# Will this change to a Trainium2 kernel pass its check?

The kernel runs 3 model parts in a row (ditl, mixerb, mamba370) on the 8 cores of one Trainium2 chip. It is written with Tile and Bass and kept as a source tree under src/, which a build step joins into one file. The check builds it, runs it in the instruction-level simulator with the race detector on, and compares the outputs with a reference. The source before the change passes.

## The change

~~~diff
--- a/src/common/memory_map.py
+++ b/src/common/memory_map.py
@@ -124,14 +124,17 @@
 _put("rst2", [128, 32], F32, "msum", "msum")
 _put("tmp2", [128, 8, 32], F32, "msum", "msum")
 _put("y2", [128, 8, 32], BF16, "msum", "end")
-_put("y2_rows", [128, 2, 1024], BF16, "end", "end", at=BUFFERS["w_o"][0])
+for _n in ("00", "01", "10", "11"):
+    _put("y2_rows" + _n, [128, 512], BF16, "end", "end", at=BUFFERS["w_o"][0] if _n == "00" else None)
 _put("mod_all_a", [128, 8, 16], F32, "boot", "end", at=166_400)
 _put("mod_all_b", [128, 8, 32], F32, "boot", "end")
 for _h in "ba":
     _put("mix_all_" + _h, [128, 8, 32], BF16, "boot", "end")
     _put("h2_all_" + _h, [128, 8, 8, 32], BF16, "boot", "end")
     _put("part_all_" + _h, [128, 8, 8, 32], BF16, "boot", "end")
-    _put("y0_all_" + _h, [128, 8, 8, 32], BF16, "boot", "end")
+_put("y0_all_a", [128, 8, 8, 32], BF16, "boot", "end")
+_put("y0_all_b", [128, 8, 6, 32], BF16, "boot", "end")
+_put("y0_rest_b", [128, 8, 2, 32], BF16, "boot", "end")
 _put("stat_all", [1, 2, 8, 32], F32, "boot", "end")
 _put("rms_all", [1, 1, 8, 32], F32, "boot", "end")
 _put("partm_all", [128, 8, 6, 32], BF16, "boot", "end")
--- a/src/common/mlp.py
+++ b/src/common/mlp.py
@@ -18,26 +18,26 @@
         last = max(m for m in range(len(made)) if banks[m] // 2 == pair)
         sec.free(made[last], prog.banks.pair(pair))
     return made
-def down_parts(prog, sec, w, hid, part, made, banks, whole=None, free=()):
+def down_parts(prog, sec, w, hid, part, made, groups, whole=None, free=()):
     nc, pe, act, dve = prog.nc, prog.pe, prog.act, prog.dve
-    tiles, last = part.shape[2], hid.shape[1] - 1
+    last = hid.shape[1] - 1
     for m in range(last + 1):
         pe.after(made[m] if made else None)
-        for i in range(tiles // 2):
+        for i, (bank, tiles) in enumerate(groups):
             if m == 0 and i < len(free):
                 pe.after(free[i])
-            out = prog.banks.f32(banks[i])
-            for ft in (2 * i, 2 * i + 1):
-                inst = nc.tensor.matmul(out[:, ft % 2 * N : (ft % 2 + 1) * N], w[:, m, ft * 128 : (ft + 1) * 128], hid[:, m, :],
-                                        start=m == 0 and ft % 2 == 0, stop=m == last, skip_group_check=True)
+            out = prog.banks.f32(bank)
+            for k, ft in enumerate(tiles):
+                inst = nc.tensor.matmul(out[:, k * N : (k + 1) * N], w[:, m, ft * 128 : (ft + 1) * 128], hid[:, m, :],
+                                        start=m == 0 and k == 0, stop=m == last, skip_group_check=True)
             if m < last:
                 continue
             ready = pe.up(inst)
-            src = out[:, 0 : 2 * N].rearrange("p (f r t) -> p f r t", f=2, r=8)
-            dst = part[:, :, 2 * i : 2 * i + 2, :].rearrange("p r f t -> p f r t")
+            src = out[:, 0 : len(tiles) * N].rearrange("p (f r t) -> p f r t", f=len(tiles), r=8)
+            dst = part[:, :, tiles[0] : tiles[-1] + 1, :].rearrange("p r f t -> p f r t")
             lane = (dve, act)[i % 2]
             lane.after(ready)
             lane.up(nc.vector.tensor_copy(dst, src) if lane is dve else nc.scalar.copy(dst, src))
-            sec.hold(lane, prog.banks.pair(banks[i] // 2), whole or part)
+            sec.hold(lane, prog.banks.pair(bank // 2), whole or part)
     sec.hold(pe, w, hid)
 
--- a/src/common/names.py
+++ b/src/common/names.py
@@ -3,7 +3,7 @@
     "mix_b": "mix_all_b", "mix_a": "mix_all_a",
     "h2_b": "h2_all_b", "h2_a": "h2_all_a",
     "part_b": "part_all_b", "part_a": "part_all_a",
-    "y0_b": "y0_all_b", "y0_a": "y0_all_a",
+    "y0_b": "y0_all_b", "y0_rest": "y0_rest_b", "y0_a": "y0_all_a",
     "stat0": "stat_all", "partm0": "partm_all", "x2": "x2_all",
     "stat1": "stat_all", "partm1": "partm_all", "y1": "y1_all",
     "rms": "rms_all", "partu": "partu_all", "y2": "h2_all_a",
--- a/src/common/store.py
+++ b/src/common/store.py
@@ -1,21 +1,29 @@
-def turn_tile(prog, bank, every, j, tiles):
-    for ft in range(tiles):
+def turn_tile(prog, bank, parts, j):
+    for i, (every, ft) in enumerate((p, ft) for p in parts for ft in range(p.shape[2])):
         for q in range(4):
-            inst = prog.nc.tensor.transpose(bank[32 * q : 32 * q + 32, ft * 128 : (ft + 1) * 128], every[:, 4 * j + q, ft, :], prog.sb("ident")[:])
+            inst = prog.nc.tensor.transpose(bank[32 * q : 32 * q + 32, i * 128 : (i + 1) * 128], every[:, 4 * j + q, ft, :], prog.sb("ident")[:])
     return inst
-def turn_rows(prog, sec, every, tiles, rows, banks, lanes):
+def turn_rows(prog, sec, parts, rows, banks, lanes):
     nc, pe = prog.nc, prog.pe
-    copied = []
+    width = rows.shape[2]
     for j in range(2):
         bank = prog.banks.b16(banks[j])
-        m = pe.up(turn_tile(prog, bank, every, j, tiles))
-        lane, src = lanes[j], bank[:, 0 : tiles * 128]
+        m = pe.up(turn_tile(prog, bank, parts, j))
+        lane, src = lanes[j], bank[:, 0:width]
         lane.after(m)
         m = lane.up(nc.vector.tensor_copy(rows[:, j, :], src) if lane is prog.dve else nc.scalar.copy(rows[:, j, :], src))
         sec.free(m, rows, prog.banks.pair(banks[j] // 2))
-        copied.append(m)
-    sec.hold(pe, every, prog.sb("ident"))
-    return copied
+    sec.hold(pe, prog.sb("ident"), *parts)
+def turn_columns(prog, sec, every, j, half, rows, bank, lane):
+    nc, pe, out = prog.nc, prog.pe, prog.banks.b16(bank)
+    for ft in range(4):
+        for q in range(4):
+            inst = nc.tensor.transpose(out[32 * q : 32 * q + 32, ft * 128 : (ft + 1) * 128], every[:, 4 * j + q, 4 * half + ft, :], prog.sb("ident")[:])
+    m = pe.up(inst)
+    sec.free(m, every, prog.sb("ident"))
+    lane.after(m)
+    m = lane.up(nc.vector.tensor_copy(rows[:], out[:, 0:512]) if lane is prog.dve else nc.scalar.copy(rows[:], out[:, 0:512]))
+    sec.free(m, rows, prog.banks.pair(bank // 2))
 def rows_out(prog, out, first, rows):
     dst = out[first : first + 256, :].rearrange("(j p) f -> p j f", p=128)
     prog.nc.sync.dma_start(out=dst, in_=rows[:])
--- a/src/ditl/attention.py
+++ b/src/ditl/attention.py
@@ -1,4 +1,3 @@
-from src.common import warm
 from src.common.softmax import exponentials, row_max
 from src.ditl import mix, mod, own, qkv
 UNITS = [(qt, head) for qt in (2, 3, 0, 1) for head in (0, 1)]
@@ -11,7 +10,7 @@
     st, ident = sb("stat2"), sb("ident")
     exp, turned, copied, valued = {}, {}, {}, {}
     with prog.section("attention") as sec:
-        sec.hold(pe, sb("qT"), sb("kT"), sb("val"), ident, sb("zeros"))
+        sec.hold(pe, sb("qT"), sb("kT"), sb("val"), ident)
         sec.hold(dve, st)
         mixed = mix.Mixer(prog, sec, UNITS)
         for u in range(DEPTH):
@@ -46,7 +45,6 @@
     rows = slice(64 * head, 64 * head + 64)
     scores, neg_max = prog.banks.f32(S_BANKS[u % 3]), st[:, NEG_MAX + u : NEG_MAX + u + 1]
     pe.after(exp.get(u - 3))
-    warm.fill(prog, scores, 1 if u < DEPTH else 2)
     m = pe.up(nc.tensor.matmul(scores, sb("qT")[rows, qt * 128 : (qt + 1) * 128], sb("kT")[rows, :], start=True, stop=True))
     m = row_max(prog, scores, neg_max, m)
     act.after(turned.get(u - 4))
--- a/src/ditl/ffn.py
+++ b/src/ditl/ffn.py
@@ -4,13 +4,13 @@
 from src.common.elementwise import along
 from src.ditl.config import B_UP, FT, OWN
 ALU = mybir.AluOpType
-UP_BANKS, DOWN_BANKS = (0, 1, 2, 3), (4, 5, 6, 7)
+UP_BANKS, DOWN = (0, 1, 2, 3), ((4, (0, 1)), (5, (2, 3)), (6, (4, 5)), (7, (6, 7)))
 def up(prog, half):
     sb, h2, hid = prog.sb, prog.sb("h2_all_" + half), prog.sb("hid_" + half)
     with prog.section("ffn_up_" + half) as sec:
         tables.load(prog, "gelu")
         if half == "b":
-            warm.keep(prog, sec, DOWN_BANKS[0], 10)
+            warm.keep(prog, sec, DOWN[0][0], 10)
         up_gelu(prog, sec, sb("w_up"), [h2[:, :, ft, :] for ft in range(FT)], hid, sb("col_a")[:, B_UP : B_UP + 4], UP_BANKS)
         if half == "a":
             tables.load(prog, "exp")
@@ -20,7 +20,7 @@
     nc, sb, pool = prog.nc, prog.sb, prog.pool
     hid, x1 = sb("hid_" + half), sb("x1_" + half)
     with prog.section("ffn_down_" + half) as sec:
-        down_parts(prog, sec, sb("w_dn"), hid, sb("part_" + half), None, DOWN_BANKS)
+        down_parts(prog, sec, sb("w_dn"), hid, sb("part_" + half), None, DOWN)
         m = pool.up(nc.gpsimd.tensor_tensor(x1[:], x1[:], along(sb("gated")[:, 1, :], OWN), ALU.add))
         sec.free(m, x1, sb("gated"))
 
--- a/src/ditl/output.py
+++ b/src/ditl/output.py
@@ -1,9 +1,9 @@
 from src.common.store import rows_out, turn_rows
-from src.ditl.config import FT
 BANKS = (6, 7)
 def store(prog, half):
     rows = prog.sb("y0_rows_" + half)
     with prog.section("y0_rows_" + half) as sec:
-        turn_rows(prog, sec, prog.sb("y0_all_" + half), FT, rows, BANKS, (prog.act, prog.dve))
+        parts = [prog.sb(n) for n in (("y0_all_b", "y0_rest_b") if half == "b" else ("y0_all_a",))]
+        turn_rows(prog, sec, parts, rows, BANKS, (prog.act, prog.dve))
     rows_out(prog, prog.outs[0], 256 if half == "b" else 0, rows)
 
--- a/src/mamba370/config.py
+++ b/src/mamba370/config.py
@@ -13,7 +13,7 @@
 U_BANKS = (3, 4, 5, 6)
 GATE_BANK = 7
 CONV_BANKS = (0, 1, 4, 5)
-RUN_BANK, DECAY_BANKS, LINK_BANK, TURN_BANK, MIX_BANKS = 1, (2, 3), 6, 4, (0, 1)
-OUT_BANKS, SS_BANK, SUM_BANK = (2, 3, 5, 7), 6, 2
+RUN_BANK, DECAY_BANKS, LINK_BANK, TURN_BANK, MIX_BANKS = 6, (2, 3), 6, 4, (0, 1)
+OUT, SS_BANK, SUM_BANK = ((2, (0, 1)), (3, (2, 3)), (5, (4, 5)), (7, (6, 7))), 6, 2
 WARM_BANK = 4
 
--- a/src/mamba370/decay.py
+++ b/src/mamba370/decay.py
@@ -1,34 +1,31 @@
 from concourse import mybir
 from src.mamba370.config import A_LOG, DECAY_BANKS, DT_BANK, DT_BIAS, HEADS, RUN_BANK
 ALU, ACTF = mybir.AluOpType, mybir.ActivationFunctionType
-def dt(prog, sec, ready):
+def exponent(prog, sec, *ready):
     nc, sb, act, dve = prog.nc, prog.sb, prog.act, prog.dve
-    pre, low, dts, a, parts, rate = (sb(n) for n in ("dt_pre", "dt_low", "dt", "a", "a_parts", "rate"))
-    src, heads = prog.banks.f32(DT_BANK), sb("heads")
-    rated = act.up(nc.scalar.activation(rate[:], heads[:, A_LOG : A_LOG + HEADS], ACTF.Exp))
+    pre, low, src, heads = sb("dt_pre"), sb("dt_low"), prog.banks.f32(DT_BANK), sb("heads")
+    act.up(nc.scalar.activation(sb("rate")[:], heads[:, A_LOG : A_LOG + HEADS], ACTF.Exp))
     dve.after(*ready)
     for j in range(2):
         m = dve.up(nc.vector.scalar_tensor_tensor(pre[:, j, :], src[:, j * HEADS : (j + 1) * HEADS], sb("tok")[:, j : j + 1],
                                                   heads[:, DT_BIAS : DT_BIAS + HEADS], ALU.mult, ALU.add))
-    read = m
     dve.after(m)
-    m = dve.up(nc.vector.tensor_scalar(low[:], pre[:], -1.0, None, ALU.mult))
-    dve.after(m)
+    dve.after(dve.up(nc.vector.tensor_scalar(low[:], pre[:], -1.0, None, ALU.mult)))
     m = dve.up(nc.vector.tensor_tensor(low[:], low[:], pre[:], ALU.min))
     act.after(m)
     act.after(act.up(nc.scalar.activation(low[:], low[:], ACTF.Exp)))
-    m = act.up(nc.scalar.activation(low[:], low[:], ACTF.Ln, bias=1.0))
-    dve.after(m)
-    m_dt = dve.up(nc.vector.scalar_tensor_tensor(dts[:], pre[:], 0.0, low[:], ALU.max, ALU.add))
-    dve.after(m_dt, rated)
-    m = dve.up(nc.vector.scalar_tensor_tensor(a[:], dts[:], -1.0, rate[:].unsqueeze(1).to_broadcast([128, 2, HEADS]), ALU.mult, ALU.mult))
-    dve.after(m)
-    m = dve.up(nc.vector.tensor_copy(parts[:, 0], a[:]))
-    dve.after(m)
-    m = dve.up(nc.vector.tensor_tensor(parts[:, 1], a[:], parts[:, 0], ALU.subtract))
     sec.hold(act, heads)
     sec.hold(dve, heads)
-    return m_dt, m, read
+    return act.up(nc.scalar.activation(low[:], low[:], ACTF.Ln, bias=1.0))
+def dt(prog, softplus):
+    nc, sb, dve = prog.nc, prog.sb, prog.dve
+    dts, a, parts = sb("dt"), sb("a"), sb("a_parts")
+    dve.after(softplus)
+    m_dt = dve.up(nc.vector.scalar_tensor_tensor(dts[:], sb("dt_pre")[:], 0.0, sb("dt_low")[:], ALU.max, ALU.add))
+    dve.after(m_dt)
+    dve.after(dve.up(nc.vector.scalar_tensor_tensor(a[:], dts[:], -1.0, sb("rate")[:].unsqueeze(1).to_broadcast([128, 2, HEADS]), ALU.mult, ALU.mult)))
+    dve.after(dve.up(nc.vector.tensor_copy(parts[:, 0], a[:])))
+    return m_dt, dve.up(nc.vector.tensor_tensor(parts[:, 1], a[:], parts[:, 0], ALU.subtract))
 def runs(prog, sec, ready, bank_free):
     nc, sb, pe, dve = prog.nc, prog.sb, prog.pe, prog.dve
     parts, step, out = sb("a_parts"), sb("steps"), prog.banks.f32(RUN_BANK)
--- a/src/mamba370/layer.py
+++ b/src/mamba370/layer.py
@@ -8,18 +8,22 @@
         warm.keep(prog, sec, GATE_BANK, 20)
         m_rst, m_tok = norm.roots(prog, sec)
         m_dt = proj.dt(prog, sec)
-        u = {tile: proj.u_tile(prog, tile) for tile in (GET, PUT, VAL, VAL + 1)}
+        u = {GET: proj.u_tile(prog, GET), PUT: proj.u_tile(prog, PUT)}
+        softplus = decay.exponent(prog, sec, m_dt, m_tok)
+        tables.load(prog, "silu")
+        ub = {GET: proj.scale_u(prog, GET, u[GET], m_rst), PUT: proj.scale_u(prog, PUT, u[PUT])}
+        silu = {}
+        for tile, other in ((GET, VAL), (PUT, VAL + 1)):
+            u[other] = proj.u_tile(prog, other)
+            silu[tile] = conv.silu(prog, tile, conv.convolve(prog, tile, (ub[tile], m_rst)))
         gates = proj.gates(prog)
-        m_dt, m_parts, dt_read = decay.dt(prog, sec, (m_dt, m_tok))
-        tables.load(prog, "silu")
-        ub = {GET: proj.scale_u(prog, GET, u[GET], m_rst)}
-        m_neg = decay.runs(prog, sec, m_parts, m_tok)
-        ub |= {tile: proj.scale_u(prog, tile, u[tile]) for tile in (PUT, VAL, VAL + 1)}
+        m_dt, m_parts = decay.dt(prog, softplus)
+        ub |= {tile: proj.scale_u(prog, tile, u[tile]) for tile in (VAL, VAL + 1)}
+        for tile in (VAL, VAL + 1):
+            silu[tile] = conv.silu(prog, tile, conv.convolve(prog, tile, (ub[tile],)))
+        m_neg = decay.runs(prog, sec, m_parts, ub[VAL + 1])
         gu = proj.scale_gates(prog, gates)
-        free = {GET: m_rst, PUT: m_neg, VAL: ub[PUT], VAL + 1: ub[VAL]}
-        silu = {}
-        for tile in (GET, PUT, VAL, VAL + 1):
-            silu[tile] = conv.silu(prog, tile, conv.convolve(prog, tile, (ub[tile], free[tile])))
+        dt_read = softplus
         spread = [decay.spread(prog, sec, 0, dt_read), decay.spread(prog, sec, 1, ub[GET])]
         linked = mixing.link(prog, sec, silu[GET], silu[PUT], ub[VAL + 1])
         m_vdt = mixing.values(prog, sec, m_dt, silu[VAL], silu[VAL + 1])
--- a/src/mamba370/out.py
+++ b/src/mamba370/out.py
@@ -4,13 +4,13 @@
 from src.common.mlp import down_parts
 from src.common.norms import inverse_root
 from src.common.partials import add_up
-from src.mamba370.config import EPS, FT, OUT_BANKS, OWN, SS_BANK, SUM_BANK, T, WARM_BANK
+from src.mamba370.config import EPS, FT, OUT, OWN, SS_BANK, SUM_BANK, T, WARM_BANK
 ALU = mybir.AluOpType
 CHANNELS = 2048
 def parts(prog, sec, gated, squares):
     nc, sb, pe, act = prog.nc, prog.sb, prog.pe, prog.act
     part, ss = sb("partu"), prog.banks.f32(SS_BANK)[:, 0:T]
-    down_parts(prog, sec, sb("w_om"), sb("m2g"), part[:, :, 0:FT, :], gated, OUT_BANKS, part)
+    down_parts(prog, sec, sb("w_om"), sb("m2g"), part[:, :, 0:FT, :], gated, OUT, part)
     pe.after(squares[-1])
     for i in range(2):
         inst = nc.tensor.matmul(ss, sb("ones")[:], sb("sqm")[:, i, :], start=i == 0, stop=i == 1)
--- a/src/mamba370/output.py
+++ b/src/mamba370/output.py
@@ -1,9 +1,12 @@
-from src.common.store import rows_out, turn_rows
-from src.mamba370.config import FT
-BANKS = (0, 7)
+from src.common.store import turn_columns
+BANKS = ((0, 3), (5, 7))
 def store(prog):
-    rows = prog.sb("y2_rows")
-    with prog.section("y2_rows") as sec:
-        turn_rows(prog, sec, prog.sb("h2_all_a"), FT, rows, BANKS, (prog.act, prog.dve))
-    rows_out(prog, prog.outs[2], 0, rows)
+    every = prog.sb("h2_all_a")
+    for j in range(2):
+        for half in range(2):
+            rows = prog.sb(f"y2_rows{j}{half}")
+            with prog.section(f"y2_rows{j}{half}") as sec:
+                turn_columns(prog, sec, every, j, half, rows, BANKS[j][half], (prog.dve, prog.act)[half])
+            queue = (prog.nc.sync, prog.nc.scalar)[half]
+            queue.dma_start(out=prog.outs[2][j * 128 : (j + 1) * 128, half * 512 : (half + 1) * 512], in_=rows[:])
 
--- a/src/mixerb/channel_mix.py
+++ b/src/mixerb/channel_mix.py
@@ -1,12 +1,12 @@
 from src.common import tables
 from src.common.mlp import down_parts, up_gelu
-from src.mixerb.config import B_UP, DOWN_BANKS, FT, UP_BANKS
+from src.mixerb.config import B_UP, DOWN, FT, UP_BANKS
 def run(prog, sec, block, ready, copied):
     sb = prog.sb
     hc, hid = sb("hc"), sb("hidm")
     bias = sb("col_b")[:, B_UP[block] : B_UP[block] + 3]
     made = up_gelu(prog, sec, sb(f"cu{block}"), [hc[:, ft, :] for ft in range(FT)], hid, bias, UP_BANKS, ready, (None, None, copied[0]))
-    down_parts(prog, sec, sb(f"cd{block}"), hid, sb(f"partm{block}"), made, DOWN_BANKS, free=(copied[0], copied[1]))
+    down_parts(prog, sec, sb(f"cd{block}"), hid, sb(f"partm{block}"), made, DOWN, free=(copied[0], copied[1], None, made[0]))
     tables.load(prog, "exp")
     sec.hold(prog.pe, hc)
     sec.hold(prog.act, sb("col_b"), hid)
--- a/src/mixerb/config.py
+++ b/src/mixerb/config.py
@@ -11,5 +11,6 @@
 ENTER_BANKS = (0, 3)
 WARM_ROWS = 0
 WARM_BANK = 4
-UP_BANKS, DOWN_BANKS, SUM_BANK = (4, 5, 6), (7, 0, 1), 2
+UP_BANKS, SUM_BANK = (4, 5, 6), 2
+DOWN = ((7, (0, 1)), (0, (2, 3)), (1, (4,)), (4, (5,)))
 
--- a/src/mixerb/output.py
+++ b/src/mixerb/output.py
@@ -1,8 +1,8 @@
 from src.common.store import rows_out, turn_rows
-from src.mixerb.config import FT, ROW_BANKS
+from src.mixerb.config import ROW_BANKS
 def store(prog):
     rows = prog.sb("y1_rows")
     with prog.section("y1_rows") as sec:
-        turn_rows(prog, sec, prog.sb("y1_all"), FT, rows, ROW_BANKS, (prog.act, prog.dve))
+        turn_rows(prog, sec, [prog.sb("y1_all")], rows, ROW_BANKS, (prog.act, prog.dve))
     rows_out(prog, prog.outs[1], 0, rows)
 
--- a/src/mixerb/rows.py
+++ b/src/mixerb/rows.py
@@ -9,11 +9,11 @@
     nc, sb, pe, act, dve = prog.nc, prog.sb, prog.pe, prog.act, prog.dve
     st, h, xn, gain = sb("row_stats"), sb("ht"), sb("xn"), sb(f"g_t{block}")
     tables.load(prog, "gelu")
-    warm.keep(prog, sec, WARM_ROWS, 16 if block else 6)
+    if block:
+        warm.keep(prog, sec, WARM_ROWS, 16)
     counted = columns(prog, sec)
     x = [prog.banks.b16(b)[:, 0:D] for b in ROW_BANKS]
-    turned = [pe.up(turn_tile(prog, prog.banks.b16(ROW_BANKS[j]), every, j, FT)) for j in range(2)]
-    warm.keep(prog, sec, WARM_ROWS, 5)
+    turned = [pe.up(turn_tile(prog, prog.banks.b16(ROW_BANKS[j]), [every], j)) for j in range(2)]
     dve.after(counted)
     shifted = dve.up(nc.vector.scalar_tensor_tensor(st[:, SHIFT : SHIFT + 2], st[:, MEAN : MEAN + 2], -1.0, st[:, RSTD : RSTD + 2], ALU.mult, ALU.mult))
     dve.after(turned[0])
--- a/src/mixerb/token_mix.py
+++ b/src/mixerb/token_mix.py
@@ -13,17 +13,16 @@
         for n in range(2):
             b = B_T[block] + n * HALF
             nc.tensor.matmul(banks.wide(m, HALF)[:, n, :], w1[:, block, m * 128 : (m + 1) * 128], line[0:1, b : b + HALF], start=True, stop=False)
-    for j in range(2):
-        pe.after(ready[j])
-        for m in range(3):
+    for m in range(3):
+        for j in range(2):
+            pe.after(ready[j] if m == 0 else None)
             for n in range(2):
                 inst = nc.tensor.matmul(banks.wide(m, HALF)[:, n, :], tu[:, j, m * 128 : (m + 1) * 128], h[:, j, n * HALF : (n + 1) * HALF],
                                         start=False, stop=j == 1)
-            if j:
-                act.after(pe.up(inst))
-                b = B_TU[block] + m
-                made.append(act.up(nc.scalar.activation(u[:, m, :].rearrange("p (n f) -> p n f", n=2), banks.wide(m, HALF), ACTF.Gelu_apprx_tanh,
-                                                        bias=sb("col_b")[:, b : b + 1])))
+        act.after(pe.up(inst))
+        b = B_TU[block] + m
+        made.append(act.up(nc.scalar.activation(u[:, m, :].rearrange("p (n f) -> p n f", n=2), banks.wide(m, HALF), ACTF.Gelu_apprx_tanh,
+                                                bias=sb("col_b")[:, b : b + 1])))
     tables.load(prog, "exp")
     sec.hold(act, sb("col_b"), u)
     parts = [(j, n, banks.wide(X1_PAIRS[j], HALF)[:, n, :]) for j in range(2) for n in range(2)]
--- a/src/schedule.py
+++ b/src/schedule.py
@@ -56,23 +56,24 @@
     for half in "ba":
         proj.project(prog, half)
         exchange.gather("h2_" + half, sb("h2_" + half))
-    prog.stream.run("loads_block0", mixerb_loads.block(prog, 0), after=sb("h2_all_a"))
+    consts.columns(prog, "b", 7)
     ffn.up(prog, "b")
     ffn.down(prog, "b")
     exchange.scatter("part_b", sb("part_b"))
+    prog.stream.run("loads_block0", mixerb_loads.block(prog, 0), after=sb("part_all_b"))
     ffn.up(prog, "a")
     finish.finish(prog, "b")
-    exchange.gather("y0_b", sb("y0_b"))
+    exchange.gather("y0_b", sb("y0_b")[:, 0:6, :])
     enter.stats(prog, 0, sb("y0_b"))
     exchange.gather_rows("stat0", sb("stat_row"))
+    token_mix.sums_of_up(prog, 0)
     ffn.down(prog, "a")
     exchange.let_pass("y0_all_b")
+    exchange.gather("y0_rest", sb("y0_b")[:, 6:8, :])
     exchange.scatter("part_a", sb("part_a"))
 def mixer(prog):
     sb, exchange = prog.sb, prog.exchange
     load_later(prog)
-    consts.columns(prog, "b", 7)
-    token_mix.sums_of_up(prog, 0)
     block.run(prog, 0, sb("y0_all_b"))
     exchange.scatter("partm0", sb("partm0"))
     finish.finish(prog, "a")
~~~

## Review

The diff moves RUN_BANK from 1 to 6, the number LINK_BANK already has in src/mamba370/config.py, and drops m_tok as the bank_free argument of decay.runs. Which lines use RUN_BANK, LINK_BANK, U_BANKS, CONV_BANKS and the other mamba370 banks?

~~~text
$ grep -rnE '(RUN|LINK|TURN|GATE|DT|SS|SUM|WARM)_BANK\b|(U|CONV|DECAY|MIX)_BANKS|bank_free' src/mamba370
src/mamba370/mixing.py:3:from src.mamba370.config import GET, HEADS, LINK_BANK, MIX_BANKS, PUT, T, TURN_BANK, VAL
src/mamba370/mixing.py:7:    uc, out = sb("uc"), prog.banks.f32(LINK_BANK)
src/mamba370/mixing.py:15:    uc, bank = sb("uc"), prog.banks.b16(TURN_BANK)
src/mamba370/mixing.py:34:        nc.tensor.matmul(prog.banks.f32(MIX_BANKS[i])[:, 0:T], sb("diag")[:, 16 + i, :], sb("uc")[:, VAL + i, :], start=True, stop=True)
src/mamba370/mixing.py:37:    out, vdt, lf = prog.banks.f32(MIX_BANKS[i]), sb("vdt"), sb("lf")
src/mamba370/mixing.py:48:    m = dve.up(nc.vector.tensor_tensor(m2[:, i, :], prog.banks.f32(MIX_BANKS[i])[:, 0:T], sb("sg")[:, i, :], ALU.mult))
src/mamba370/proj.py:3:from src.mamba370.config import DT_BANK, GATE_BANK, HEADS, KT, T, U_BANKS, W_DT, W_GATE, W_U
src/mamba370/proj.py:7:    y, w, out = sb("y1_all"), sb("w_in"), prog.banks.f32(DT_BANK)
src/mamba370/proj.py:21:    return channels(prog, prog.banks.f32(U_BANKS[tile])[:, 0:T], W_U[tile])
src/mamba370/proj.py:23:    out = prog.banks.f32(GATE_BANK)
src/mamba370/proj.py:30:    return dve.up(nc.vector.tensor_tensor(sb("ub")[:, tile, 3 : 3 + T], prog.banks.f32(U_BANKS[tile])[:, 0:T], sb("rst")[:], ALU.mult))
src/mamba370/proj.py:34:    src = prog.banks.f32(GATE_BANK)[:, 0 : 2 * T].rearrange("p (i t) -> p i t", i=2)
src/mamba370/config.py:12:ENTER_BANK, DT_BANK = 0, 2
src/mamba370/config.py:13:U_BANKS = (3, 4, 5, 6)
src/mamba370/config.py:14:GATE_BANK = 7
src/mamba370/config.py:15:CONV_BANKS = (0, 1, 4, 5)
src/mamba370/config.py:16:RUN_BANK, DECAY_BANKS, LINK_BANK, TURN_BANK, MIX_BANKS = 1, (2, 3), 6, 4, (0, 1)
src/mamba370/config.py:17:OUT_BANKS, SS_BANK, SUM_BANK = (2, 3, 5, 7), 6, 2
src/mamba370/config.py:18:WARM_BANK = 4
src/mamba370/layer.py:3:from src.mamba370.config import GATE_BANK, GET, G_O, HEADS, PUT, VAL
src/mamba370/layer.py:8:        warm.keep(prog, sec, GATE_BANK, 20)
src/mamba370/layer.py:35:        warm.keep(prog, sec, GATE_BANK, 4)
src/mamba370/decay.py:2:from src.mamba370.config import A_LOG, DECAY_BANKS, DT_BANK, DT_BIAS, HEADS, RUN_BANK
src/mamba370/decay.py:7:    src, heads = prog.banks.f32(DT_BANK), sb("heads")
src/mamba370/decay.py:32:def runs(prog, sec, ready, bank_free):
src/mamba370/decay.py:34:    parts, step, out = sb("a_parts"), sb("steps"), prog.banks.f32(RUN_BANK)
src/mamba370/decay.py:36:    pe.after(ready, bank_free)
src/mamba370/decay.py:47:def spread(prog, sec, head, bank_free):
src/mamba370/decay.py:49:    parts, step, out = sb("a_parts"), sb("steps"), prog.banks.f32(DECAY_BANKS[head % 2])
src/mamba370/decay.py:51:    pe.after(bank_free)
src/mamba370/decay.py:61:    src, out, neg = prog.banks.f32(DECAY_BANKS[head % 2]), sb("fade"), sb("neg_run")
src/mamba370/conv.py:2:from src.mamba370.config import CONV_BANKS, T
src/mamba370/conv.py:6:    out = prog.banks.f32(CONV_BANKS[tile])[:, 0:T]
src/mamba370/conv.py:14:    return act.up(nc.scalar.activation(sb("uc")[:, tile, :], prog.banks.f32(CONV_BANKS[tile])[:, 0:T], ACTF.Silu))
src/mamba370/out.py:7:from src.mamba370.config import EPS, FT, OUT_BANKS, OWN, SS_BANK, SUM_BANK, T, WARM_BANK
src/mamba370/out.py:12:    part, ss = sb("partu"), prog.banks.f32(SS_BANK)[:, 0:T]
src/mamba370/out.py:25:    bank = prog.banks.f32(SUM_BANK)
src/mamba370/out.py:27:        warm.keep(prog, sec, WARM_BANK, 18)
src/mamba370/out.py:36:        sec.hold(dve, y2, y1, rst, tmp, prog.banks.pair(SUM_BANK // 2))
~~~

The grep answered it: only decay.py in src/mamba370 uses RUN_BANK, only mixing.py uses LINK_BANK, and U_BANKS[3] is also 6. From decay.py line 36 in that result: what does decay.runs write into bank 6, which engine reads it back, and does its returned mark stand after that read?

~~~text
$ cat -n src/mamba370/decay.py | sed -n '1,75p'
1	from concourse import mybir
2	from src.mamba370.config import A_LOG, DECAY_BANKS, DT_BANK, DT_BIAS, HEADS, RUN_BANK
3	ALU, ACTF = mybir.AluOpType, mybir.ActivationFunctionType
4	def dt(prog, sec, ready):
5	    nc, sb, act, dve = prog.nc, prog.sb, prog.act, prog.dve
6	    pre, low, dts, a, parts, rate = (sb(n) for n in ("dt_pre", "dt_low", "dt", "a", "a_parts", "rate"))
7	    src, heads = prog.banks.f32(DT_BANK), sb("heads")
8	    rated = act.up(nc.scalar.activation(rate[:], heads[:, A_LOG : A_LOG + HEADS], ACTF.Exp))
9	    dve.after(*ready)
10	    for j in range(2):
11	        m = dve.up(nc.vector.scalar_tensor_tensor(pre[:, j, :], src[:, j * HEADS : (j + 1) * HEADS], sb("tok")[:, j : j + 1],
12	                                                  heads[:, DT_BIAS : DT_BIAS + HEADS], ALU.mult, ALU.add))
13	    read = m
14	    dve.after(m)
15	    m = dve.up(nc.vector.tensor_scalar(low[:], pre[:], -1.0, None, ALU.mult))
16	    dve.after(m)
17	    m = dve.up(nc.vector.tensor_tensor(low[:], low[:], pre[:], ALU.min))
18	    act.after(m)
19	    act.after(act.up(nc.scalar.activation(low[:], low[:], ACTF.Exp)))
20	    m = act.up(nc.scalar.activation(low[:], low[:], ACTF.Ln, bias=1.0))
21	    dve.after(m)
22	    m_dt = dve.up(nc.vector.scalar_tensor_tensor(dts[:], pre[:], 0.0, low[:], ALU.max, ALU.add))
23	    dve.after(m_dt, rated)
24	    m = dve.up(nc.vector.scalar_tensor_tensor(a[:], dts[:], -1.0, rate[:].unsqueeze(1).to_broadcast([128, 2, HEADS]), ALU.mult, ALU.mult))
25	    dve.after(m)
26	    m = dve.up(nc.vector.tensor_copy(parts[:, 0], a[:]))
27	    dve.after(m)
28	    m = dve.up(nc.vector.tensor_tensor(parts[:, 1], a[:], parts[:, 0], ALU.subtract))
29	    sec.hold(act, heads)
30	    sec.hold(dve, heads)
31	    return m_dt, m, read
32	def runs(prog, sec, ready, bank_free):
33	    nc, sb, pe, dve = prog.nc, prog.sb, prog.pe, prog.dve
34	    parts, step, out = sb("a_parts"), sb("steps"), prog.banks.f32(RUN_BANK)
35	    tri, ones = step[:, 0:128], step[:, 128:256]
36	    pe.after(ready, bank_free)
37	    for j, terms in enumerate((((tri, 0),), ((ones, 0), (tri, 1)))):
38	        n = 0
39	        for mat, tile in terms:
40	            for p in range(2):
41	                inst = nc.tensor.matmul(out[:, j * HEADS : (j + 1) * HEADS], mat, parts[:, p, tile, :], start=n == 0, stop=n == 2 * len(terms) - 1)
42	                n += 1
43	    m = pe.up(inst)
44	    sec.hold(pe, parts, step)
45	    dve.after(m)
46	    return dve.up(nc.vector.tensor_scalar(sb("neg_run")[:].rearrange("p j h -> p (j h)"), out[:, 0 : 2 * HEADS], -1.0, None, ALU.mult))
47	def spread(prog, sec, head, bank_free):
48	    nc, sb, pe = prog.nc, prog.sb, prog.pe
49	    parts, step, out = sb("a_parts"), sb("steps"), prog.banks.f32(DECAY_BANKS[head % 2])
50	    tri2 = step[:, 0:128].unsqueeze(1).to_broadcast([128, 2, 128])
51	    pe.after(bank_free)
52	    nc.tensor.matmul(out[:, 0:384], sb("ident")[:], sb("mask3")[:], start=True, stop=False)
53	    for p in range(2):
54	        nc.tensor.matmul(out[:, 0:384], parts[:, p, 0, head : head + 1].to_broadcast([128, 128]), step[:], start=False, stop=False)
55	        inst = nc.tensor.matmul(out[:, 128:384].rearrange("p (b t) -> p b t", b=2), parts[:, p, 1, head : head + 1].to_broadcast([128, 128]), tri2,
56	                                start=False, stop=p == 1)
57	    sec.hold(pe, sb("mask3"), sb("ident"))
58	    return pe.up(inst)
59	def fade(prog, head, *ready):
60	    nc, sb, act = prog.nc, prog.sb, prog.act
61	    src, out, neg = prog.banks.f32(DECAY_BANKS[head % 2]), sb("fade"), sb("neg_run")
62	    act.after(*ready)
63	    for j, cols in enumerate((slice(0, 256), slice(256, 384))):
64	        m = act.up(nc.scalar.activation(out[:, head, cols], src[:, cols], ACTF.Exp, bias=neg[:, j, head : head + 1]))
65	    return m
~~~

From mixing.py line 7 of the grep, LINK_BANK is written by mixing.link, which the diff's layer.py gives ub[VAL + 1] and not m_neg. Which mark does mixing.link wait for before its first write of bank 6?

~~~text
$ cat -n src/mamba370/mixing.py | sed -n '1,60p'
1	from concourse import mybir
2	from src.common.elementwise import along
3	from src.mamba370.config import GET, HEADS, LINK_BANK, MIX_BANKS, PUT, T, TURN_BANK, VAL
4	ALU, ACTF = mybir.AluOpType, mybir.ActivationFunctionType
5	def link(prog, sec, *ready):
6	    nc, sb, pe, dve = prog.nc, prog.sb, prog.pe, prog.dve
7	    uc, out = sb("uc"), prog.banks.f32(LINK_BANK)
8	    pe.after(*ready)
9	    nc.tensor.matmul(out[:, 0:T], uc[:, PUT, 0:128], uc[:, GET, :], start=True, stop=True)
10	    m = pe.up(nc.tensor.matmul(out[:, T : T + 128], uc[:, PUT, 128:256], uc[:, GET, 128:256], start=True, stop=True))
11	    dve.after(m)
12	    return dve.up(nc.vector.tensor_copy(sb("link")[:], out[:, 0:384]))
13	def values(prog, sec, m_dt, *ready):
14	    nc, sb, pe, dve = prog.nc, prog.sb, prog.pe, prog.dve
15	    uc, bank = sb("uc"), prog.banks.b16(TURN_BANK)
16	    pe.after(*ready)
17	    for j in range(2):
18	        for i in range(2):
19	            inst = nc.tensor.transpose(bank[:, j * 256 + i * 128 : j * 256 + (i + 1) * 128], uc[:, VAL + i, j * 128 : (j + 1) * 128], sb("ident")[:])
20	    m = pe.up(inst)
21	    dve.after(m, m_dt)
22	    for j in range(2):
23	        src = bank[:, j * 256 : (j + 1) * 256].rearrange("p (h e) -> p h e", h=HEADS)
24	        dst = sb("vdt")[:, j, :].rearrange("p (h e) -> p h e", h=HEADS)
25	        m = dve.up(nc.vector.tensor_tensor(dst, src, along(sb("dt")[:, j, :], 64), ALU.mult))
26	    return m
27	def weights(prog, head, *ready):
28	    nc, sb, dve = prog.nc, prog.sb, prog.dve
29	    dve.after(*ready)
30	    return dve.up(nc.vector.tensor_tensor(sb("lf")[:, head, :], sb("fade")[:, head, :], sb("link")[:], ALU.mult))
31	def skips(prog):
32	    nc, sb = prog.nc, prog.sb
33	    for i in range(2):
34	        nc.tensor.matmul(prog.banks.f32(MIX_BANKS[i])[:, 0:T], sb("diag")[:, 16 + i, :], sb("uc")[:, VAL + i, :], start=True, stop=True)
35	def heads(prog, i, *ready):
36	    nc, sb, pe = prog.nc, prog.sb, prog.pe
37	    out, vdt, lf = prog.banks.f32(MIX_BANKS[i]), sb("vdt"), sb("lf")
38	    pe.after(*ready)
39	    for h in (2 * i, 2 * i + 1):
40	        rows = slice(64 * (h % 2), 64 * (h % 2) + 64)
41	        nc.tensor.matmul(out[rows, 0:T], vdt[:, 0, h * 64 : (h + 1) * 64], lf[:, h, 0:T], start=False, stop=False, skip_group_check=True)
42	        inst = nc.tensor.matmul(out[rows, 128:T], vdt[:, 1, h * 64 : (h + 1) * 64], lf[:, h, T:384], start=False, stop=True, skip_group_check=True)
43	    return pe.up(inst)
44	def gate(prog, i, g_o, *ready):
45	    nc, sb, act, dve = prog.nc, prog.sb, prog.act, prog.dve
46	    m2 = sb("m2")
47	    dve.after(*ready)
48	    m = dve.up(nc.vector.tensor_tensor(m2[:, i, :], prog.banks.f32(MIX_BANKS[i])[:, 0:T], sb("sg")[:, i, :], ALU.mult))
49	    act.after(m)
50	    squared = act.up(nc.scalar.activation(sb("sqm")[:, i, :], m2[:, i, :], ACTF.Square))
51	    dve.after(m)
52	    return dve.up(nc.vector.tensor_scalar(sb("m2g")[:, i, :], m2[:, i, :], g_o, None, ALU.mult)), squared
~~~

decay.py lines 41 to 46 answered it: PE writes bank 6 and the mark returned follows the DVE read into neg_run. mixing.py lines 8 to 12 show link waiting on its ready marks alone before overwriting columns 0 to T of bank 6, with no m_neg among them in the diff. What stands between these calls on PE in layer.py, and where is m_neg waited for?

~~~text
$ cat -n src/mamba370/layer.py | sed -n '1,60p'
1	from src.common import tables, warm
2	from src.mamba370 import conv, decay, mixing, norm, out, proj
3	from src.mamba370.config import GATE_BANK, GET, G_O, HEADS, PUT, VAL
4	def run(prog):
5	    sb = prog.sb
6	    act, dve = prog.act, prog.dve
7	    with prog.section("mamba") as sec:
8	        warm.keep(prog, sec, GATE_BANK, 20)
9	        m_rst, m_tok = norm.roots(prog, sec)
10	        m_dt = proj.dt(prog, sec)
11	        u = {tile: proj.u_tile(prog, tile) for tile in (GET, PUT, VAL, VAL + 1)}
12	        gates = proj.gates(prog)
13	        m_dt, m_parts, dt_read = decay.dt(prog, sec, (m_dt, m_tok))
14	        tables.load(prog, "silu")
15	        ub = {GET: proj.scale_u(prog, GET, u[GET], m_rst)}
16	        m_neg = decay.runs(prog, sec, m_parts, m_tok)
17	        ub |= {tile: proj.scale_u(prog, tile, u[tile]) for tile in (PUT, VAL, VAL + 1)}
18	        gu = proj.scale_gates(prog, gates)
19	        free = {GET: m_rst, PUT: m_neg, VAL: ub[PUT], VAL + 1: ub[VAL]}
20	        silu = {}
21	        for tile in (GET, PUT, VAL, VAL + 1):
22	            silu[tile] = conv.silu(prog, tile, conv.convolve(prog, tile, (ub[tile], free[tile])))
23	        spread = [decay.spread(prog, sec, 0, dt_read), decay.spread(prog, sec, 1, ub[GET])]
24	        linked = mixing.link(prog, sec, silu[GET], silu[PUT], ub[VAL + 1])
25	        m_vdt = mixing.values(prog, sec, m_dt, silu[VAL], silu[VAL + 1])
26	        mixing.skips(prog)
27	        m_sg = conv.silu_gates(prog, gu)
28	        tables.load(prog, "exp")
29	        fades = [decay.fade(prog, h, spread[h], m_neg) for h in (0, 1)]
30	        for h in (2, 3):
31	            spread.append(decay.spread(prog, sec, h, fades[h - 2]))
32	            fades.append(decay.fade(prog, h, spread[h]))
33	        lf = [mixing.weights(prog, h, fades[h], linked) for h in range(HEADS)]
34	        prog.pe.after(gu)
35	        warm.keep(prog, sec, GATE_BANK, 4)
36	        gated, squares = [], []
37	        for i in range(2):
38	            m = mixing.heads(prog, i, lf[2 * i + 1], m_vdt)
39	            g, s = mixing.gate(prog, i, sb("col_b")[:, G_O + i : G_O + i + 1], m, m_sg)
40	            gated.append(g)
41	            squares.append(s)
42	        out.parts(prog, sec, gated, squares)
43	        tables.load(prog, "exp")
44	        work = [sb(n) for n in ("rst", "tok", "ub", "gu", "uc", "sg", "dt_pre", "dt_low", "dt", "a", "a_parts", "rate", "neg_run",
45	                                "fade", "link", "lf", "vdt", "m2", "m2g", "sqm", "diag", "col_b", "ident")]
46	        for lane in prog.lanes:
47	            sec.hold(lane, *work)
48	        for lane in (act, dve):
49	            sec.hold(lane, *prog.banks.pairs)
~~~

layer.py answered it: line 29 passes m_neg to decay.fade on ACT, old line 19 passed it to convolve PUT on PE, and the diff drops that one. So hazard one is bank 6 between neg_run and link. Hazards two to four: y0_rest counts, bank 4 in DOWN, and moved sums_of_up and loads. Where are after, up, hold, free, sections, col_b and sums defined?

~~~text
$ grep -rnE 'def (after|up|hold|free|section|f32|pair|columns|sums_of_up|let_pass|gather|scatter|convolve|fill|keep)\b|y0_all_|let_pass|"col_b"|"sums|"zeros"' src
src/ditl/output.py:7:        turn_rows(prog, sec, prog.sb("y0_all_" + half), FT, rows, BANKS, (prog.act, prog.dve))
src/ditl/attention.py:14:        sec.hold(pe, sb("qT"), sb("kT"), sb("val"), ident, sb("zeros"))
src/ditl/ffn.py:8:def up(prog, half):
src/mixerb/sums.py:9:    x1, parts, bias = sb("x1m"), sb("partm_all"), sb("col_b")[:, B_DN[block] : B_DN[block] + FT]
src/mixerb/sums.py:21:        sec.free(m, out, prog.banks.pair(SUM_BANK // 2), sb("col_b"))
src/mixerb/rows.py:31:def columns(prog, sec):
src/mixerb/channel_norm.py:9:    x1, xc, hc, st, col = sb("x1m"), sb("xc"), sb("hc"), sb("stat3"), sb("col_b")
src/mixerb/channel_mix.py:7:    bias = sb("col_b")[:, B_UP[block] : B_UP[block] + 3]
src/mixerb/channel_mix.py:12:    sec.hold(prog.act, sb("col_b"), hid)
src/mixerb/token_mix.py:26:                                                        bias=sb("col_b")[:, b : b + 1])))
src/mixerb/token_mix.py:28:    sec.hold(act, sb("col_b"), u)
src/mixerb/token_mix.py:46:def sums_of_up(prog, block):
src/schedule.py:41:    prog.stream.run("loads_later", loads, after=prog.sb("y0_all_b"))
src/schedule.py:69:    exchange.let_pass("y0_all_b")
src/schedule.py:76:    block.run(prog, 0, sb("y0_all_b"))
src/schedule.py:85:    exchange.let_pass("x2_all")
src/common/warm.py:1:def fill(prog, out, n):
src/common/warm.py:3:        inst = prog.nc.tensor.matmul(out, prog.sb("ident")[:], prog.sb("zeros")[:], start=True, stop=True)
src/common/warm.py:5:def keep(prog, sec, bank, n):
src/common/warm.py:7:    sec.free(prog.pe.up(inst), prog.sb("zeros"), prog.sb("ident"), prog.banks.pair(bank // 2))
src/common/banks.py:7:    def pair(self, i):
src/common/banks.py:9:    def f32(self, bank):
src/common/names.py:6:    "y0_b": "y0_all_b", "y0_a": "y0_all_a",
src/common/lanes.py:7:    def up(self, inst):
src/common/lanes.py:11:    def after(self, *marks):
src/common/lanes.py:24:    def free(self, mark, *tensors):
src/common/lanes.py:26:    def hold(self, lane, *tensors):
src/common/memory_map.py:16:_put("zeros", [128, 512], BF16, "boot", "end")
src/common/memory_map.py:35:_put("col_b", [128, 74], F32, "boot", "end")
src/common/memory_map.py:134:    _put("y0_all_" + _h, [128, 8, 8, 32], BF16, "boot", "end")
src/common/consts.py:16:        m = pool.up(nc.gpsimd.memset(sb("zeros")[:], 0.0))
src/common/consts.py:17:        sec.free(m, sb("zeros"))
src/common/consts.py:37:def columns(prog, name, bank, table=None):
src/common/exchange.py:15:    def gather(self, name, mine):
src/common/exchange.py:18:    def scatter(self, name, mine):
src/common/exchange.py:23:    def let_pass(self, buffer):
src/common/program.py:20:    def section(self, name):
src/mamba370/norm.py:13:    nc, dve, w, col = prog.nc, prog.dve, prog.sb("w_in"), prog.sb("col_b")
src/mamba370/layer.py:39:            g, s = mixing.gate(prog, i, sb("col_b")[:, G_O + i : G_O + i + 1], m, m_sg)
src/mamba370/layer.py:45:                                "fade", "link", "lf", "vdt", "m2", "m2g", "sqm", "diag", "col_b", "ident")]
(42 lines in all)
~~~

The grep placed after, up, hold and free in src/common/lanes.py lines 7 to 26, col_b and zeros in memory_map.py at boot to end, and the exchange calls in exchange.py lines 15 to 23. Does lanes.py make a lane wait only on the marks it is handed, so that an unlisted mark such as m_neg stays unwaited by PE?

~~~text
$ cat -n src/common/lanes.py | sed -n '1,60p'
1	from concourse import mybir
2	ENGINES = ("pe", "act", "dve", "pool")
3	class Lane:
4	    def __init__(self, tc, name, engine):
5	        self.name, self.eng, self.n = name, engine, 0
6	        self.sem = tc.alloc_semaphore("lane_" + name)
7	    def up(self, inst):
8	        inst.then_inc(self.sem, 1)
9	        self.n += 1
10	        return (self, self.n)
11	    def after(self, *marks):
12	        for m in marks:
13	            if m is not None:
14	                self.eng.wait_ge(m[0].sem, m[1])
15	class Section:
16	    def __init__(self, prog, name):
17	        self.prog, self.name, self.done, self.held = prog, name, {}, []
18	    def __enter__(self):
19	        for lane in self.prog.lanes:
20	            lane.n = 0
21	        self.guard = self.prog.tc.tile_critical(name=self.name, done=self.done)
22	        self.guard.__enter__()
23	        return self
24	    def free(self, mark, *tensors):
25	        self.done.setdefault((mark[0].sem, mark[1]), []).extend(t[:] for t in tensors)
26	    def hold(self, lane, *tensors):
27	        self.held.append((lane, tensors))
28	    def loaded(self, sem, count, *tensors):
29	        self.done.setdefault((sem, count), []).extend(t[:] for t in tensors)
30	    def __exit__(self, kind, value, trace):
31	        if kind is None:
32	            for lane, tensors in [h for h in self.held if h[0].n]:
33	                self.free((lane, lane.n), *tensors)
34	            for lane in self.prog.lanes:
35	                if lane.n:
36	                    self.done.setdefault((lane.sem, lane.n), [])
37	        return self.guard.__exit__(kind, value, trace)
38	def make_lanes(tc):
39	    nc = tc.nc
40	    return [Lane(tc, n, e) for n, e in zip(ENGINES, (nc.tensor, nc.scalar, nc.vector, nc.gpsimd))]
~~~

lanes.py lines 11 to 14 answered it: after only issues wait_ge for the marks listed. Link's remaining marks are silu[GET], silu[PUT] and ub[VAL + 1]. In conv.py, on which engines do convolve and silu run, and does either wait carry a DVE mark as late as m_neg?

~~~text
$ cat -n src/mamba370/conv.py | sed -n '1,30p'
1	from concourse import mybir
2	from src.mamba370.config import CONV_BANKS, T
3	ACTF = mybir.ActivationFunctionType
4	def convolve(prog, tile, ready):
5	    nc, sb, pe = prog.nc, prog.sb, prog.pe
6	    out = prog.banks.f32(CONV_BANKS[tile])[:, 0:T]
7	    pe.after(*ready)
8	    for tap in range(4):
9	        inst = nc.tensor.matmul(out, sb("diag")[:, 4 * tile + tap, :], sb("ub")[:, tile, tap : tap + T], start=tap == 0, stop=tap == 3)
10	    return pe.up(inst)
11	def silu(prog, tile, ready):
12	    nc, sb, act = prog.nc, prog.sb, prog.act
13	    act.after(ready)
14	    return act.up(nc.scalar.activation(sb("uc")[:, tile, :], prog.banks.f32(CONV_BANKS[tile])[:, 0:T], ACTF.Silu))
15	def silu_gates(prog, ready):
16	    nc, sb, act = prog.nc, prog.sb, prog.act
17	    act.after(ready)
18	    return act.up(nc.scalar.activation(sb("sg")[:].rearrange("p i t -> p (i t)"), sb("gu")[:].rearrange("p i t -> p (i t)"), ACTF.Silu))
~~~

conv.py answered it: convolve runs on PE and silu on ACT, each waiting only on its arguments, so no wait there reaches m_neg; hazard one remains open with nothing found ordering it. For the moved calls of the diff's schedule hunk, what stands before and after sums_of_up, columns, loads_block0 and the y0_b gather in src/schedule.py?

~~~text
$ cat -n src/schedule.py | sed -n '32,92p'
32	    prog.stream.run("loads_ditl", ditl_loads.rest(prog) + mixerb_loads.rows(prog) + [(vec, vectors)])
33	def load_own(prog):
34	    vec = prog.sb("vec_b")
35	    prog.read_rank("pool")
36	    loads = ditl_loads.sliced(prog, consts.dram(prog.nc)) + [(vec, mamba_loads.own_taps(prog, vec))]
37	    prog.stream.run("loads_own", loads, "pool")
38	def load_later(prog):
39	    prog.read_rank("sp")
40	    loads = mixerb_loads.block(prog, 1) + mamba_loads.all_of(prog) + mamba_loads.own_values(prog)
41	    prog.stream.run("loads_later", loads, after=prog.sb("y0_all_b"))
42	def ditl(prog):
43	    sb, exchange = prog.sb, prog.exchange
44	    consts.columns(prog, "m", 7)
45	    consts.columns(prog, "a", 7)
46	    mod.add_ones(prog)
47	    norm1.normalize(prog)
48	    qkv.project(prog)
49	    attention.attend(prog)
50	    exchange.gather("mod_b", sb("mod_mine_b"))
51	    for half in "ba":
52	        exchange.scatter("mix_" + half, sb("mixT_" + half))
53	    mod.add_rest(prog)
54	    own.biases(prog)
55	    consts.later(prog)
56	    for half in "ba":
57	        proj.project(prog, half)
58	        exchange.gather("h2_" + half, sb("h2_" + half))
59	    prog.stream.run("loads_block0", mixerb_loads.block(prog, 0), after=sb("h2_all_a"))
60	    ffn.up(prog, "b")
61	    ffn.down(prog, "b")
62	    exchange.scatter("part_b", sb("part_b"))
63	    ffn.up(prog, "a")
64	    finish.finish(prog, "b")
65	    exchange.gather("y0_b", sb("y0_b"))
66	    enter.stats(prog, 0, sb("y0_b"))
67	    exchange.gather_rows("stat0", sb("stat_row"))
68	    ffn.down(prog, "a")
69	    exchange.let_pass("y0_all_b")
70	    exchange.scatter("part_a", sb("part_a"))
71	def mixer(prog):
72	    sb, exchange = prog.sb, prog.exchange
73	    load_later(prog)
74	    consts.columns(prog, "b", 7)
75	    token_mix.sums_of_up(prog, 0)
76	    block.run(prog, 0, sb("y0_all_b"))
77	    exchange.scatter("partm0", sb("partm0"))
78	    finish.finish(prog, "a")
79	    output.store(prog, "b")
80	    token_mix.sums_of_up(prog, 1)
81	    sums.add(prog, 0, sb("x2_own"))
82	    exchange.gather("x2", sb("x2_own"))
83	    enter.stats(prog, 1, sb("x2_own"))
84	    exchange.gather_rows("stat1", sb("stat_row"))
85	    exchange.let_pass("x2_all")
86	    exchange.gather("y0_a", sb("y0_a"))
87	    mamba_setup.diagonals(prog)
88	    block.run(prog, 1, sb("x2_all"))
89	    exchange.scatter("partm1", sb("partm1"))
90	    output.store(prog, "a")
91	    mamba_norm.fold_gain(prog)
92	    sums.add(prog, 1, sb("y1"))
~~~

schedule.py answered it: the new y0_rest gather falls between let_pass and the part_a scatter, lines 69 to 70, and sums_of_up moves from line 75 to before ffn.down a. How does src/common/exchange.py, which an earlier grep named at lines 15 to 23, order and count gathers, and what does let_pass wait for?

~~~text
$ cat -n src/common/exchange.py | sed -n '1,80p'
1	from src.common.names import BUFFER
2	class Exchange:
3	    def __init__(self, prog):
4	        self.prog = prog
5	        self.slot = {name: i for i, name in enumerate(BUFFER)}
6	    def open(self):
7	        outs = [self.prog.sb(name)[:] for name in dict.fromkeys(BUFFER.values())]
8	        return self.prog.tc.collective(replica_groups=[list(range(8))], sems=len(BUFFER), shared_outs=outs)
9	    def attach(self, handle):
10	        self.handle = handle
11	    def _send(self, name, mine, **pattern):
12	        sem, every = self.handle.sems[self.slot[name]], self.prog.sb(BUFFER[name])
13	        inc = self.handle.remote_dma_broadcast_einops(every[:], mine[:], remote_sem=sem, **pattern)
14	        self.handle.wait_inc(sem, inc, acquire=[every[:]])
15	    def gather(self, name, mine):
16	        dims = " ".join("abcd"[: len(mine.shape) - 1])
17	        self._send(name, mine, repeat=f"R p {dims} -> S p R {dims}")
18	    def scatter(self, name, mine):
19	        dims = " ".join("abcd"[: len(mine.shape) - 2])
20	        self._send(name, mine, rearrange=f"R p S {dims} -> S p R {dims}")
21	    def gather_rows(self, name, mine):
22	        self._send(name, mine, repeat="R p w t -> S p w R t")
23	    def let_pass(self, buffer):
24	        nc = self.prog.nc
25	        nc.gpsimd.keepalive_nop([nc.gpsimd.lower_ap(self.prog.sb(buffer)[:])])
~~~

exchange.py answered it: lines 5 to 14 give each name its own semaphore slot with its own increment, so y0_rest cannot meet the counts of y0_b; let_pass issues a Pool no-op reading the buffer. For sums_of_up and loads_block0 moved in the diff, where do w_o, cu0, cd0 and the sums' tiles lie in memory_map.py, and in which phases?

~~~text
$ grep -rnE '^BUFFERS|_put\(|def |assert|raise|for _' src/common/memory_map.py
5:BUFFERS = {}
7:def _put(name, shape, dtype, born, dies, at=None):
15:_put("ident", [128, 128], BF16, "boot", "end", at=0)
16:_put("zeros", [128, 512], BF16, "boot", "end")
17:_put("steps", [128, 384], BF16, "boot", "end")
18:_put("mask3", [128, 384], BF16, "boot", "end")
19:_put("ones", [128, 128], BF16, "boot", "end")
20:_put("pick32", [128, 2, 32], F32, "boot", "boot")
21:_put("pick", [128, 2, 32], BF16, "boot", "end")
22:_put("b_v", [1, 128], BF16, "boot", "qkv")
23:_put("rows", [1, 2176], BF16, "boot", "sum1")
24:_put("w1", [1, 2, 384], BF16, "attn", "sum1")
25:_put("one", [1, 1], F32, "boot", "end")
26:_put("one_row", [1, 128], F32, "boot", "end")
27:_put("stat_row", [1, 2, 32], F32, "fin", "sum0")
28:_put("rms_row", [1, 1, 32], F32, "sum1", "sum1")
29:_put("ones_row", [1, 512], BF16, "boot", "end")
30:_put("vec_a", [22, 128], BF16, "boot", "attn")
31:_put("vec_m", [48, 128], BF16, "boot", "mod")
32:_put("vec_b", [74, 128], BF16, "boot", "attn")
33:_put("col_a", [128, 22], F32, "boot", "end")
34:_put("col_m", [128, 48], F32, "boot", "qkv")
35:_put("col_b", [128, 74], F32, "boot", "end")
36:_put("eps", [128, 2], F32, "boot", "end")
37:_put("heads", [128, 12], BF16, "boot", "end")
38:_put("skip", [128, 4], F32, "boot", "end")
39:_put("cond_in", [1, 128], BF16, "boot", "mod")
40:_put("cond", [128, 1], BF16, "mod", "mod")
41:_put("mod_mine_a", [128, 16], F32, "mod", "mod")
42:_put("mod_mine_b", [128, 32], F32, "mod", "mod")
43:_put("mod", [128, 48], F32, "norm1", "end")
44:_put("stat1", [128, 4, 16], F32, "norm1", "norm1")
45:_put("gated", [128, 2, 8], F32, "norm1", "end")
46:_put("cen", [128, 8, 32], F32, "proj", "end")
47:_put("sq", [128, 8, 32], BF16, "proj", "end")
48:_put("root", [128, 32], F32, "proj", "end")
49:_put("stat2", [128, 64], F32, "attn", "attn")
50:_put("w_mod_a", [128, 2048], BF16, "boot", "mod", at=16_384)
51:_put("w_mod_b", [128, 4096], BF16, "boot", "mod")
52:_put("w_q", [128, 8, 128], BF16, "boot", "qkv")
(128 lines in all)
~~~

The grep showed col_b, w1 and rows living past the moved calls, vec_b born at boot, and cut off before w_o, so those lines did not show w_o, cu0 or cd0; that placement is still open. For the reordered loop and moved sums_of_up of the diff, which banks and loaded tiles does src/mixerb/token_mix.py use and wait for?

~~~text
$ cat -n src/mixerb/token_mix.py | sed -n '1,60p'
1	from concourse import mybir
2	from src.common import tables
3	from src.mixerb.config import B_T, B_TD, B_TU, HALF, W1_BANK, X1_PAIRS
4	ACTF = mybir.ActivationFunctionType
5	def mix(prog, sec, block, every, ready, free):
6	    nc, sb, banks = prog.nc, prog.sb, prog.banks
7	    pe, act = prog.pe, prog.act
8	    h, u, tu, td, line, ones, w1 = sb("ht"), sb("u"), sb(f"tu{block}"), sb(f"td{block}"), sb("rows"), sb("ones_row"), sb("w1")
9	    sec.hold(pe, h, tu, td, line, ones, u, w1, every, sb("ident"))
10	    made = []
11	    pe.after(free)
12	    for m in range(3):
13	        for n in range(2):
14	            b = B_T[block] + n * HALF
15	            nc.tensor.matmul(banks.wide(m, HALF)[:, n, :], w1[:, block, m * 128 : (m + 1) * 128], line[0:1, b : b + HALF], start=True, stop=False)
16	    for j in range(2):
17	        pe.after(ready[j])
18	        for m in range(3):
19	            for n in range(2):
20	                inst = nc.tensor.matmul(banks.wide(m, HALF)[:, n, :], tu[:, j, m * 128 : (m + 1) * 128], h[:, j, n * HALF : (n + 1) * HALF],
21	                                        start=False, stop=j == 1)
22	            if j:
23	                act.after(pe.up(inst))
24	                b = B_TU[block] + m
25	                made.append(act.up(nc.scalar.activation(u[:, m, :].rearrange("p (n f) -> p n f", n=2), banks.wide(m, HALF), ACTF.Gelu_apprx_tanh,
26	                                                        bias=sb("col_b")[:, b : b + 1])))
27	    tables.load(prog, "exp")
28	    sec.hold(act, sb("col_b"), u)
29	    parts = [(j, n, banks.wide(X1_PAIRS[j], HALF)[:, n, :]) for j in range(2) for n in range(2)]
30	    for j, n, out in parts:
31	        pe.after(made[0] if j else None)
32	        first = B_TD[block] + j * 128
33	        nc.tensor.matmul(out, line[0:1, first : first + 128], ones[0:1, 0:HALF], start=True, stop=False)
34	        for ft in range(3):
35	            for q in range(4):
36	                nc.tensor.matmul(out[32 * q : 32 * q + 32, ft * 128 : (ft + 1) * 128], every[:, 4 * j + q, 3 * n + ft, :], sb("ident")[:],
37	                                 start=False, stop=False)
38	    mixed = []
39	    for m in range(3):
40	        pe.after(made[m])
41	        for j, n, out in parts:
42	            inst = nc.tensor.matmul(out, td[:, m, j * 128 : (j + 1) * 128], u[:, m, n * HALF : (n + 1) * HALF], start=False, stop=m == 2)
43	            if m == 2 and n == 1:
44	                mixed.append(pe.up(inst))
45	    return mixed
46	def sums_of_up(prog, block):
47	    nc, sb, pe, act, w1 = prog.nc, prog.sb, prog.pe, prog.act, prog.sb("w1")
48	    tu, out = sb(f"tu{block}"), prog.banks.f32(W1_BANK)[0:1, 0:384]
49	    with prog.section(f"w_tu_sums{block}") as sec:
50	        for j in range(2):
51	            inst = nc.tensor.matmul(out, sb("ones")[:, 0:1], tu[:, j, :], start=j == 0, stop=j == 1)
52	        m = pe.up(inst)
53	        sec.free(m, tu, sb("ones"))
54	        act.after(m)
55	        m = act.up(nc.scalar.copy(w1[:, block, :], out))
56	        sec.free(m, w1, prog.banks.pair(W1_BANK // 2))
~~~

token_mix.py answered it: sums_of_up uses W1_BANK, tu and w1 inside its own section, whose frees name them, and mix waits ready[0] and ready[1] before a j matmul in both orders. The w_o, cu0 and cd0 placement stays open. Inside a section with hand-made waits, do the docs say who orders accesses and whether the race detector covers PSUM?

~~~text
$ grep -rnE 'tile_critical|[Rr]ace detect|[Dd]ata race|vector clock|happens.before|detect_race' docs
(library or docs, not printed)
~~~

The docs answered it: Tile adds no wait from one instruction of a tile_critical body to another, and the race detector reports unordered accesses by two engines to one PSUM bank and quadrant. Link's wait list lacks m_neg, so bank 6 is unordered between the DVE read and the PE overwrite. Placement of w_o, cu0 and cd0, and bank 4 in DOWN, remain open. Does the check report this race?

## Verdict

1. The diff moves RUN_BANK from 1 to 6, which is also LINK_BANK and U_BANKS[3] (config.py 13 and 16).
2. Before: runs used bank 1, link bank 6. Convolve PUT reused bank 1 after waiting for m_neg (layer.py 19 to 22). The diff drops that wait.
3. Now runs waits for ub[VAL + 1], so its write follows the U read of bank 6. PE writes bank 6 and DVE reads it into neg_run (decay.py 41 to 46); that read's mark is m_neg.
4. Link then overwrites columns 0 to 384 of bank 6 on PE (mixing.py 8 to 10). It waits for silu[GET], silu[PUT] and ub[VAL + 1], all earlier than m_neg. Both spreads between wait for softplus and ub[GET]. Convolve and silu wait for their arguments (conv.py 7 and 13). Lane.after adds nothing unlisted (lanes.py 11 to 14); fade waits for m_neg on ACT.
5. The section is a tile_critical body (lanes.py 21), and Tile adds no wait from one of its instructions to another; the detector works by PSUM bank and quadrant. This weighs most and should fire: PE write against DVE read.
6. Closed: y0_rest has its own semaphore (exchange.py 5 to 14); token_mix keeps both ready waits, and its residual reads feature tiles 0 to 5 (lines 34 to 36).
7. Open, weighed lower: DOWN's bank 4, placement of y2_rows, the moved loads, and any deadlock from the moved sums_of_up.

Forecast: data race.

## The check

~~~text
tile_stack_ditl_mixerb_mamba370.py: 56 modules, 1771 lines
E   concourse.bass_interp.WorkerRaceCondition: Worker process crashed during simulation: 1 (exit code 1), 2 (exit code 1), 3 (exit code 1), 4 (exit code 1), 5 (exit code 1), 6 (exit code 1), 7 (exit code 1), 8 (exit code 1)
E   Worker 1 raised bass_rust.PsumBankConflict: PSUM bank conflict (core 0): PE WRITE(pair3) and the earlier DVE READ(pair3) both use PSUM bank 6, partitions 0-31, and nothing orders them: the earlier instruction is DVE instruction #158 and engine PE is only synchronized with DVE instructions through #157. Two engines may not access one 2048-byte PSUM bank within the same 32-partition quadrant at the same time, reads included and whether or not their bytes overlap (here partitions 0-127 on DVE and 0-127 on PE): the bank is one single-ported RAM per partition and the hardware does not arbitrate. On trn2 the NEFF runs to completion and NRT reports TRAINIUM_NC_ERROR_TYPE_PSUM_COLLISION (NRT_EXEC_COMPLETED_WITH_ERR, code 1004), a colliding read can return corrupted data and a colliding Activation or DVE write is mostly dropped; measured for every pairing of a PE write, an Activation read or write and a DVE read or write in one block, clean across quadrants and across banks. Order the two with a semaphore wait, or put them on different banks. (neuron-cc's scheduler fences such pairs, in a
E   Prior Instruction I-2623 : DVE TensorScalarPtr wait:S[lane_pe]>=140 out=[dt.float32@timed_kernel/neg_run_211_set:[[8, 128], [1, 8]]] in=[dt.float32@pair3_set:[[1024, 128], [1, 8]], -1] op0=AluOpType.mult reverse0=False op1=AluOpType.bypass reverse1=False apply_transpose=False is_tensor_scalar_addr=False is_scalar_tensor_tensor=False is_tensor_tensor_scan=False negate_second_output=False  update:S[lane_dve]++1 layer=timed_kernel
E   Current Instruction I-2641 :  PE Matmult wait:S[lane_dve]>=157 out=[dt.float32@pair3_set:[[1024, 128], [1, 256]]] in=[dt.bfloat16@timed_kernel/uc_202_set:[[1024, 128], [1, 256]], dt.bfloat16@timed_kernel/uc_202_set+256:[[1024, 128], [1, 128]]] start_tensor_calc=True stop_tensor_calc=True tile_size=(128, 128) tile_position=(0, 0)  layer=timed_kernel
E   Prior READ AP: PhysicalAccessPattern(ap=[[1024, 128], [1, 8]], offset=0, dtype=dt.float32, dynamic_ap_info=None, memref='pair3', memsetref='pair3_set', shape_register=None, bass_ap=None)
E   Current WRITE AP: PhysicalAccessPattern(ap=[[1024, 128], [1, 256]], offset=0, dtype=dt.float32, dynamic_ap_info=None, memref='pair3', memsetref='pair3_set', shape_register=None, bass_ap=None)
E   Prior Instruction Traceback:
E     File "test_sim_stack_ditl_mixerb_mamba370.py", line 1161, in test_tile_stack_ditl_mixerb_mamba370
E       _rtest()
E     File "test_sim_stack_ditl_mixerb_mamba370.py", line 867, in test_tile_stack_ditl_mixerb_mamba370
E       _ret = tile_stack_ditl_mixerb_mamba370_kernel(tc, ins, outs)
E     File "src/main.py:8, in tile_stack_ditl_mixerb_mamba370_kernel
E       schedule__run(tc, ins, outs)
E     File "src/schedule.py:28, in schedule__run
E       schedule__mamba(prog)
E     File "src/schedule.py:98, in schedule__mamba
E       mamba370_layer__run(prog)
E     File "src/mamba370/layer.py:24, in mamba370_layer__run
E       m_neg = mamba370_decay__runs(prog, sec, m_parts, ub[mamba370_config__VAL + 1])
E     File "src/mamba370/decay.py:43, in mamba370_decay__runs
E       return dve.up(nc.vector.tensor_scalar(sb("neg_run")[:].rearrange("p j h -> p (j h)"), out[:, 0 : 2 * mamba370_config__HEADS], -1.0, None, mamba370_decay__ALU.mult))
E   Current Instruction Traceback:
E     File "test_sim_stack_ditl_mixerb_mamba370.py", line 1161, in test_tile_stack_ditl_mixerb_mamba370
E       _rtest()
E     File "test_sim_stack_ditl_mixerb_mamba370.py", line 867, in test_tile_stack_ditl_mixerb_mamba370
E       _ret = tile_stack_ditl_mixerb_mamba370_kernel(tc, ins, outs)
E     File "src/main.py:8, in tile_stack_ditl_mixerb_mamba370_kernel
E       schedule__run(tc, ins, outs)
E     File "src/schedule.py:28, in schedule__run
E       schedule__mamba(prog)
E     File "src/schedule.py:98, in schedule__mamba
E       mamba370_layer__run(prog)
E     File "src/mamba370/layer.py:28, in mamba370_layer__run
E       linked = mamba370_mixing__link(prog, sec, silu[mamba370_config__GET], silu[mamba370_config__PUT], ub[mamba370_config__VAL + 1])
E     File "src/mamba370/mixing.py:9, in mamba370_mixing__link
E       nc.tensor.matmul(out[:, 0:mamba370_config__T], uc[:, mamba370_config__PUT, 0:128], uc[:, mamba370_config__GET, :], start=True, stop=True)
E   (The other workers' errors are in this exception's `raised`, and on stderr.)
1 failed
~~~

## Finding the cause

The check answered it: PsumBankConflict on bank 6, with PE synchronized with DVE instructions through #157 while the neg_run read is #158. The m_neg mark is produced later on the DVE lane than ub[VAL + 1], so waiting for it covers both. Does replacing the mark in the link line order the read before the overwrite, and does anything else in the changed kernel then fail?

The message names a PE Matmult writing pair3, bank 6, unordered against DVE instruction #158, which reads that bank into neg_run; on the DVE lane PE has waited for 157 and no further. The DVE read is the last line of decay.runs, and the PE write is the first matmul of mixing.link (mixing.py:9). The change set RUN_BANK to 6, already LINK_BANK, and moved runs after the scaling of VAL and VAL + 1. Before, runs used bank 1, and convolve PUT carried m_neg as its wait on PE; the change dropped that. Link still waits for ub[VAL + 1], which is DVE 157, one instruction before m_neg, so PE can overwrite the bank while DVE is still reading the running sums.

~~~diff
--- a/src/mamba370/layer.py
+++ b/src/mamba370/layer.py
@@ -25,7 +25,7 @@
         gu = proj.scale_gates(prog, gates)
         dt_read = softplus
         spread = [decay.spread(prog, sec, 0, dt_read), decay.spread(prog, sec, 1, ub[GET])]
-        linked = mixing.link(prog, sec, silu[GET], silu[PUT], ub[VAL + 1])
+        linked = mixing.link(prog, sec, silu[GET], silu[PUT], m_neg)
         m_vdt = mixing.values(prog, sec, m_dt, silu[VAL], silu[VAL + 1])
         mixing.skips(prog)
         m_sg = conv.silu_gates(prog, gu)
~~~

PE then waits for DVE 158 before link writes bank 6, so this conflict should disappear. The wait cannot block, since runs and its DVE read precede link in program order. The check likely passes, though parts of the kernel that run after this point have not been exercised yet in the simulator.

~~~text
tile_stack_ditl_mixerb_mamba370.py: 56 modules, 1771 lines
Relative error of output 0 in the simulator: 2.312e-03
Relative error of output 1 in the simulator: 5.176e-03
Relative error of output 2 in the simulator: 6.714e-03
1 passed
~~~

## Why

The change sets RUN_BANK to 6 in src/mamba370/config.py, the bank LINK_BANK already names. In decay.runs PE writes the running sums there and DVE reads them into neg_run; m_neg is the mark of that read. mixing.link then writes the bank on PE, but its one DVE mark was ub[VAL + 1]; the check raised PsumBankConflict on bank 6, with PE synchronized with DVE through #157 and the read being #158. Putting m_neg in place of ub[VAL + 1] in src/mamba370/layer.py was the one edit, and the check then passed, which bears this out.

Here the bank of the running sums held where PE's next write to it followed a wait for m_neg (convolve PUT before the change, link after the fix), and failed where link waited for the DVE mark just before.

Read before the verdict: src/mamba370/decay.py:1-75, src/mamba370/mixing.py:1-60, src/mamba370/layer.py:1-60, src/common/lanes.py:1-60, src/mamba370/conv.py:1-30, src/schedule.py:32-92, src/common/exchange.py:1-80, src/mixerb/token_mix.py:1-60.
